# Will this change to a Trainium2 kernel pass its check?

The kernel runs 3 model parts in a row (w2v, aftf, olmo1) on the 8 cores of one Trainium2 chip. It is written with Tile and Bass and kept as a source tree under src/, which a build step joins into one file. The check builds it, runs it in the instruction-level simulator with the race detector on, and compares the outputs with a reference. The source before the change passes.

## The change

~~~diff
--- a/src/schedule.py
+++ b/src/schedule.py
@@ -35,35 +35,37 @@
         w2v_enter.rows_first(K)
         gather(K, "h0_1", "h0_s")
         both = attend.Attend(K, (w2v.A, w2v.B))
-        attend.steps(K, both, 12, qkv.Rest(K, load.project(K) + load.kept(K) + load.after(K) + load.up(K)), head=lambda s: w2v_enter.tiles(K, s))
+        rest = qkv.Rest(K, load.project(K) + load.kept(K) + load.after(K) + load.up(K))
+        attend.steps(K, both, 12, rest, head=lambda s: w2v_enter.tiles(K, s))
         scatter(K, "mixA_d", "mixA_s")
-        attend.steps(K, both, 5, kept=attend.FLIPS)
+        attend.steps(K, both, 5, rest, kept=attend.FLIPS)
         project.matmuls(K, A, aftf_load.rows(K) + olmo1_load.gate_up(K, "up00"))
         project.statistics(K, A)
         project.norm(K, A)
         project.columns(K, A)
         gather(K, "hA_d", "hA_s")
         project.bias(K, A)
-        attend.steps(K, both, 9)
-        scatter(K, "mixB_d", "mixB_s")
+        attend.steps(K, both, 7)
         tables.load(K, ACTF.Gelu_apprx_tanh)
         mlp.run(K, A, range(4), loads=load.down(K) + olmo1_load.vectors(K) + aftf_load.positions(K) + olmo1_load.gate_up(K, "up01"))
         mlp.run(K, A, downs=range(4))
         scatter(K, "pA_d0", "pA_s0")
         mlp.run(K, A, downs=range(4, 8))
         pA = scatter(K, "pA_d1", "pA_s1", later=True)
-        project.matmuls(K, B)
-        project.statistics(K, B)
+        attend.steps(K, both, 4)
         aftf_load.columns(K)
         pA()
+        scatter(K, "mixB_d", "mixB_s")
     with exchange.round_of(K, 5, "x1_d", "hB_d", "mix2_d", "h2_d0", "h2_d1"):
         finish.run(K, A, ("stg2", 0), aftf_load.early(K) + aftf_load.after(K))
         enter.run(K, a["yA"])
         project.columns(K, aftf_groups.ENTER)
         x1 = gather(K, "x1_d", "x1_s", later=True)
+        project.matmuls(K, B)
+        near.weigh(K)
+        project.statistics(K, B)
         project.norm(K, B)
         project.columns(K, B)
-        near.weigh(K)
         near.flip(K)
         olmo1_load.cast(K)
         x1()
--- a/src/w2v/attend.py
+++ b/src/w2v/attend.py
@@ -12,7 +12,7 @@
         yield q - g.spans[b][0], q // 256, q % 256 // 32, (stop - q) // 32
         q = stop
 FLIPS = (4, 6)
-BREAK = 2
+BREAK = 4
 class Attend:
     def __init__(self, K, groups):
         self.K, self.s, self.i = K, None, 0
--- a/src/w2v/enter.py
+++ b/src/w2v/enter.py
@@ -42,10 +42,13 @@
         s.last(s.pe, a["rows0"], a["rows1"], a["ones"], a["ident"], a["xe1"], a["h0_0"], a["wk1"], a["xt0"], a["xt1"], a.pair[2])
         s.last(s.pool, st, a["power"])
         s.free(normal[-1], a["xt0"], a["xt1"], a["xt2"], a["xt3"])
+        s.free(sums, a["sq"], a["xt3"], a["xt4"])
+        for mark in done[0]:
+            s.free(mark, a["h0_0"], a.pair[0])
         for e in (s.act, s.dve):
-            s.last(e, a["h0_0"], a["vec0"], st, a.pair[0], a.pair[3])
+            s.last(e, a["vec0"], st, a.pair[3])
         s.last(s.dve, a["vec1"])
-        s.last(s.act, a["sq"], a["xt3"], a["xt4"], a.pair[2])
+        s.last(s.act, a.pair[2])
 def tiles(K, s):
     nc, a, st = K.nc, K.A, K.A["st1"]
     third = norms.rstd(s, nc, st[:, 4:5, :], EPS, a["power"][:, 0:1], norms.moments(s, nc, st[:, 4, :], D))
--- a/src/w2v/plan.py
+++ b/src/w2v/plan.py
@@ -52,7 +52,7 @@
     "bd1": (68 * KB, (96, 1024), BF16, 0, 13),
     "st1": (62 * KB + 512, (128, 6, 16), F32, 0, 1),
     "stg1": (197 * KB + 768, (128, 2, 16), F32, 4, 13),
-    "att1": (63 * KB, (128, 22, 4), F32, 2, 6),
+    "att1": (63 * KB, (128, 24, 4), F32, 2, 6),
     "zg": (64 * KB, (96, 1024), BF16, 4, 7),
 }
 
--- a/src/w2v/qkv.py
+++ b/src/w2v/qkv.py
@@ -38,9 +38,9 @@
 def parity(cols, odd):
     return cols.rearrange("p (i two) -> p i two", two=2)[:, :, odd]
 class Rest:
-    CHUNKS = {2: (1, 1), 3: (1, 1), 4: (1, 1), 5: (2, 1), 6: (1, 1), 7: (1, 0), 8: (1, 1), 9: (1, 1), 10: (1, 0), 11: (1, 0)}
+    CHUNKS = {2: (1, 1), 3: (1, 1), 4: (1, 1), 5: (2, 1), 6: (1, 1), 7: (1, 0), 12: (3, 0), 13: (0, 1), 14: (0, 1), 15: (0, 1)}
     WARM = {0: 3, 1: 3, 2: 1}
-    NEEDS = (5, 10, 11)
+    NEEDS = (5, 11, 12)
     def __init__(self, K, loads):
         self.K, self.h0, self.h1, self.marks, self.loads = K, K.A["h0_0"], K.A["h0_1"], [], loads
         self.free = {5: [], 7: []}
@@ -52,14 +52,10 @@
         n = self.CHUNKS.get(i, (0, 0))[place]
         for _ in range(n):
             next(self.pieces)
-        if n:
-            s.last(s.pe, self.h0, self.h1, *(K.A[f"w{n}1"] for n in "qkv"))
-            for e in (s.act, s.dve):
-                s.last(e, K.A.pair[2], K.A.pair[3])
         if place and i in self.WARM:
             warm.matmuls(K, K.A.bank(5), self.WARM[i])
             s.last(s.pe, K.A["ident"], K.A.pair[2])
-    def project(self, bank, cols, w, tokens, by, last=True):
+    def project(self, bank, cols, w, tokens, by, block=1):
         ps = self.K.A.bank(bank)[:, cols]
         self.s.pe.wait(*self.free[bank])
         for k in range(8):
@@ -67,8 +63,10 @@
             if k < 7 and k % by == by - 1:
                 yield
         self.full = self.s.pe.tick(step)
+        self.s.last(self.s.pe, self.K.A[w], self.K.A[f"h0_{block}"])
     def ready(self, bank, mark):
         self.free[bank] = [mark]
+        self.s.last(mark[0], self.K.A.pair[bank // 2])
         self.marks.append(mark)
     def all(self):
         K, h0, h1 = self.K, self.h0, self.h1
@@ -98,7 +96,7 @@
         s.last(s.act, vT)
         self.ready(7, valued(K, s, s.act, 5, 5, ps, s.pe.tick(step)))
         yield
-        yield from self.project(7, slice(0, 320), "wq1", lambda k: parity(h0[:, k, :], 0), 3)
+        yield from self.project(7, slice(0, 320), "wq1", lambda k: parity(h0[:, k, :], 0), 3, block=0)
         self.ready(7, queries(K, self.s, "B", 0, 320, seven[:, 0:320], self.full))
         yield
         yield from self.project(7, slice(0, 192), "wq1", lambda k: self.some(k, 0), 8)
~~~

## Review

The diff moves mixB scatter and B matmuls, reshapes Rest.CHUNKS and the last-access marks in src/w2v/qkv.py and enter.py. What does src/schedule.py order around these steps?

~~~text
$ cat -n src/schedule.py | sed -n '1,80p'
1	from src.aftf import enter, mix, near
2	from src.aftf import groups as aftf_groups
3	from src.aftf import load as aftf_load
4	from src.aftf import plan as aftf_plan
5	from src.common import arena, consts, exchange, finish, mlp, project, stores, tables, warm
6	from src.common.context import Kernel
7	from src.common.types import ACTF
8	from src.olmo1 import down, gateup
9	from src.olmo1 import enter as olmo1_enter
10	from src.olmo1 import fold as olmo1_fold
11	from src.olmo1 import load as olmo1_load
12	from src.olmo1 import plan as olmo1_plan
13	from src.w2v import attend, load, qkv
14	from src.w2v import enter as w2v_enter
15	from src.w2v import config as w2v
16	from src.w2v import plan as w2v_plan
17	from src.w2v.groups import GROUP
18	PLAN = {**consts.PLAN, **w2v_plan.PLAN, **aftf_plan.PLAN, **olmo1_plan.PLAN}
19	def run(tc, ins, outs):
20	    nc = tc.nc
21	    with nc.sbuf_tensor("arena", [128, arena.SIZE // 4], arena.F32) as slab:
22	        K = Kernel(tc, ins, outs, arena.Arena(nc, slab, PLAN))
23	        with tc.manual_schedule():
24	            stages(K)
25	def stages(K):
26	    a, load_ = K.A, K.stream.issue
27	    A, B, (C, D), P = GROUP["A"], GROUP["B"], aftf_groups.STRIPES, aftf_groups.PROJECT
28	    load_(K, "first", load.first(K))
29	    load.entered(K)
30	    consts.make(K)
31	    qkv.zeros(K)
32	    load_(K, "late_rows", load.late_rows(K))
33	    K.read_rank()
34	    with exchange.round_of(K, 6, "h0_1", "mixA_d", "mixB_d", "hA_d", "pA_d0", "pA_d1"):
35	        w2v_enter.rows_first(K)
36	        gather(K, "h0_1", "h0_s")
37	        both = attend.Attend(K, (w2v.A, w2v.B))
38	        attend.steps(K, both, 12, qkv.Rest(K, load.project(K) + load.kept(K) + load.after(K) + load.up(K)), head=lambda s: w2v_enter.tiles(K, s))
39	        scatter(K, "mixA_d", "mixA_s")
40	        attend.steps(K, both, 5, kept=attend.FLIPS)
41	        project.matmuls(K, A, aftf_load.rows(K) + olmo1_load.gate_up(K, "up00"))
42	        project.statistics(K, A)
43	        project.norm(K, A)
44	        project.columns(K, A)
45	        gather(K, "hA_d", "hA_s")
46	        project.bias(K, A)
47	        attend.steps(K, both, 9)
48	        scatter(K, "mixB_d", "mixB_s")
49	        tables.load(K, ACTF.Gelu_apprx_tanh)
50	        mlp.run(K, A, range(4), loads=load.down(K) + olmo1_load.vectors(K) + aftf_load.positions(K) + olmo1_load.gate_up(K, "up01"))
51	        mlp.run(K, A, downs=range(4))
52	        scatter(K, "pA_d0", "pA_s0")
53	        mlp.run(K, A, downs=range(4, 8))
54	        pA = scatter(K, "pA_d1", "pA_s1", later=True)
55	        project.matmuls(K, B)
56	        project.statistics(K, B)
57	        aftf_load.columns(K)
58	        pA()
59	    with exchange.round_of(K, 5, "x1_d", "hB_d", "mix2_d", "h2_d0", "h2_d1"):
60	        finish.run(K, A, ("stg2", 0), aftf_load.early(K) + aftf_load.after(K))
61	        enter.run(K, a["yA"])
62	        project.columns(K, aftf_groups.ENTER)
63	        x1 = gather(K, "x1_d", "x1_s", later=True)
64	        project.norm(K, B)
65	        project.columns(K, B)
66	        near.weigh(K)
67	        near.flip(K)
68	        olmo1_load.cast(K)
69	        x1()
70	        gather(K, "hB_d", "hB_s")
71	        project.bias(K, B)
72	        warm.run(K, 5)
73	        mix.run(K, aftf_load.late(K) + olmo1_load.gate_up(K, "gate00"))
74	        scatter(K, "mix2_d", "mix2_s")
75	        fold = olmo1_fold.Fold(K, 0)
76	        olmo1_fold.steps(K, fold, 8)
77	        mlp.run(K, B, (0, 1))
78	        project.matmuls(K, P, aftf_load.mlp(K) + olmo1_load.gate_up(K, "gate01"))
79	        project.statistics(K, P)
80	        project.norm(K, P)
~~~

src/schedule.py lines 38 to 47 run 12, 5 and 9 attention steps (26), and the change runs 12, 5, 7 and 4 (28). What does src/w2v/attend.py do per step, with BREAK and FLIPS?

~~~text
$ cat -n src/w2v/attend.py | sed -n '1,80p'
1	from src.common.section import section
2	from src.common.types import ACTF, ALU, AX
3	from src.w2v.config import BLOCK
4	from src.w2v.load import BV
5	def units(g, b):
6	    q0, n = g.spans[b]
7	    return [(g, b, e, q0 + 128 * i, 128 * i) for i in range(n // 128) for e in range(2)] + [(g, b, None, q0 + n - 64, n - 64)]
8	def pieces(g, b):
9	    q, end = g.spans[b][0], sum(g.spans[b])
10	    while q < end:
11	        stop = min(end, (q // 256 + 1) * 256)
12	        yield q - g.spans[b][0], q // 256, q % 256 // 32, (stop - q) // 32
13	        q = stop
14	FLIPS = (4, 6)
15	BREAK = 2
16	class Attend:
17	    def __init__(self, K, groups):
18	        self.K, self.s, self.i = K, None, 0
19	        first, second = ([u for b in range(2) for u in units(g, b)] for g in groups)
20	        self.todo = first + [None] * BREAK + second
21	        self.exps, self.scaled, self.flipped, self.copied, self.mixed = [], [], [], [], []
22	    def into(self, s):
23	        self.s = s
24	    def ends(self, i):
25	        if not 0 <= i < len(self.todo) or not self.todo[i]:
26	            return False
27	        after = self.todo[i + 1] if i + 1 < len(self.todo) else None
28	        return not after or after[:2] != self.todo[i][:2]
29	    def at(self, i):
30	        return self.todo[i] if 0 <= i < len(self.todo) else None
31	    def step(self, rest=None):
32	        K, s, i, n = self.K, self.s, self.i, len(self.todo)
33	        if self.at(i - 4):
34	            self.copied.append(copy(K, s, self.todo[i - 4], i - 4, *self.flipped[i - 4]))
35	        elif 0 <= i - 4 < n:
36	            self.copied.append(self.copied[-1])
37	        if rest:
38	            rest.go(s, i, 0)
39	        if self.at(i):
40	            self.exps.append(weigh(K, s, self.todo[i], i, self.exps[-2:-1], [m for m, _ in self.flipped[i - 4 : i - 3]]))
41	        elif i < n:
42	            self.exps.append(self.exps[-1])
43	        if rest:
44	            rest.go(s, i, 1)
45	        if self.at(i - 3):
46	            self.flipped.append(flip(K, s, i - 3, FLIPS[(i - 3) % 2], self.scaled[i - 3], self.copied[-2:-1]))
47	        elif 0 <= i - 3 < n:
48	            self.flipped.append((self.flipped[-1][0], FLIPS[(i - 3) % 2]))
49	        if self.at(i - 1):
50	            self.scaled.append(scale(K, s, i - 1, self.exps[i - 1]))
51	        elif 0 <= i - 1 < n:
52	            self.scaled.append(self.scaled[-1])
53	        if self.ends(i - 4):
54	            self.mixed.append(mix(K, s, *self.todo[i - 4][:2], self.copied[-2:], self.mixed[-1:]))
55	        self.i += 1
56	def weigh(K, s, unit, i, pair_free, p_free):
57	    nc, a = K.nc, K.A
58	    g, b, e, q0, _ = unit
59	    q, pair, p, att = a["q" + g.name], a.pair[i % 2], a[f"p{i % 4}"], a["att1"]
60	    st = att[:, i, :]
61	    s.pe.wait(*pair_free)
62	    for half in range(2):
63	        c = BLOCK * b + 320 * half
64	        for e1 in (0, 1) if e is None else (e,):
65	            rows, kT = slice(64 * e1, 64 * e1 + 64), a[f"kT{e1}"]
66	            out, cols = (pair[rows, half, 0:320], slice(q0, q0 + 64)) if e is None else (pair[:, half, 0:320], slice(q0, q0 + 128))
67	            step = nc.tensor.matmul(out, lhsT=q[:, cols], rhs=kT[:, c : c + 320], start=True, stop=True)
68	    s.dve.wait(s.pe.tick(step))
69	    top = s.dve.tick(nc.vector.tensor_reduce(out=st[:, 0:1], in_=pair[:, :, 0:320], axis=AX.XY, op=ALU.max, negate=True))
70	    s.act.wait(top, *p_free)
71	    out = p[:, :].rearrange("p (h c) -> p h c", h=2)
72	    s.last(s.pe, q, a["kT0"], a["kT1"])
73	    s.last(s.act, pair, att, p)
74	    return s.act.tick(nc.scalar.activation(out=out, in_=pair[:, :, 0:320], func=ACTF.Exp, bias=st[:, 0:1], scale=1.0, accum_out=st[:, 1:2]))
75	def scale(K, s, i, ready):
76	    nc, p, att = K.nc, K.A[f"p{i % 4}"], K.A["att1"]
77	    st = att[:, i, :]
78	    s.dve.wait(ready)
79	    s.dve.wait(s.dve.tick(nc.vector.reciprocal(st[:, 2:3], st[:, 1:2])))
80	    s.last(s.dve, p, att)
~~~

Which remaining lines of src/w2v/attend.py, if any, place tiles, marks and waits for the rest of the steps?

~~~text
$ cat -n src/w2v/attend.py | sed -n '81,160p'
81	    return s.dve.tick(nc.vector.tensor_scalar(out=p[:, :], in0=p[:, :], scalar1=st[:, 2:3], scalar2=None, op0=ALU.mult))
82	def flip(K, s, i, bank, ready, bank_free):
83	    nc, p, ps = K.nc, K.A[f"p{i % 4}"], K.A.half(bank)
84	    s.pe.wait(ready, *bank_free)
85	    for r in range(5):
86	        step = nc.tensor.transpose(ps[:, 128 * r : 128 * r + 128], p[:, 128 * r : 128 * r + 128], K.A["ident"][:, :])
87	    s.last(s.pe, p, K.A["ident"], K.A.pair[bank // 2])
88	    return s.pe.tick(step), bank
89	def copy(K, s, unit, i, ready, bank):
90	    nc, a = K.nc, K.A
91	    _, b, e, _, c = unit
92	    cols = a.half(bank)[:, 0:640].rearrange("p (r t) -> p r t", r=5)
93	    clock, put = (s.dve, nc.vector.tensor_copy) if i % 4 == 3 else (s.act, nc.scalar.copy)
94	    clock.wait(ready)
95	    for e1 in (0, 1) if e is None else (e,):
96	        pT, n = a[f"pT{2 * b + e1}"], 64 if e is None else 128
97	        step = put(pT[:, :, c : c + n], cols[:, :, 64 * e1 : 64 * e1 + 64] if e is None else cols)
98	        s.last(clock, pT, a.pair[bank // 2])
99	    return clock.tick(step)
100	def mix(K, s, g, b, ready, bank_free):
101	    nc, a, n = K.nc, K.A, g.spans[b][1]
102	    out, mixed = a.bank(5)[:, 0:n], a[f"mix{g.name}_s"]
103	    s.pe.wait(*ready, *bank_free)
104	    for r in range(5):
105	        for e in range(2):
106	            rows, pT = slice(64 * e, 64 * e + 64), a[f"pT{2 * b + e}"]
107	            step = nc.tensor.matmul(out[rows, :], lhsT=a["v"][:, 5 * b + r, rows], rhs=pT[:, r, 0:n], start=r == 0, stop=r == 4)
108	            s.last(s.pe, pT, a["v"])
109	    s.dve.wait(s.pe.tick(step))
110	    for c, h, s0, ns in pieces(g, b):
111	        dst, src = mixed[:, s0 : s0 + ns, 32 * h : 32 * h + 32], out[:, c : c + 32 * ns].rearrange("p (s i) -> p s i", i=32)
112	        step = nc.vector.tensor_scalar(out=dst, in0=src, scalar1=a["vec1"][:, BV : BV + 1], scalar2=None, op0=ALU.add)
113	    s.last(s.dve, mixed, a["vec1"], a.pair[2])
114	    return s.dve.tick(step)
115	def steps(K, attend, n, rest=None, kept=FLIPS[:1], head=None):
116	    with section(K, f"attend{attend.i}") as s:
117	        if head:
118	            head(s)
119	        attend.into(s)
120	        for _ in range(n):
121	            attend.step(rest)
122	    assert len(attend.copied) == len(attend.flipped) or attend.flipped[-1][1] in kept, "the transposes of a paused unit would be lost"
~~~

The change reshapes Rest.CHUNKS and the last marks. How many pieces does Rest yield in src/w2v/qkv.py?

~~~text
$ cat -n src/w2v/qkv.py | sed -n '1,80p'
1	from src.common import warm
2	from src.common.types import ACTF, ALU
3	from src.w2v.config import BLOCK
4	from src.w2v.load import BK, BQ
5	def features(K, ps, w, cols):
6	    for k in range(8):
7	        step = K.nc.tensor.matmul(ps, lhsT=K.A[w][:, k, :], rhs=cols(k), start=k == 0, stop=k == 7)
8	    return step
9	def values(K, ps, cols):
10	    for k in range(8):
11	        step = K.nc.tensor.matmul(ps, lhsT=cols(k), rhs=K.A["wv1"][:, k, :], start=k == 0, stop=k == 7)
12	    return step
13	def zeros(K):
14	    for e in range(2):
15	        K.nc.gpsimd.memset(K.A[f"kT{e}"][64 - 64 * e : 128 - 64 * e, :], 0.0)
16	def keys(K, s, clock, c, n, ps, full):
17	    nc = K.nc
18	    clock.wait(full)
19	    for e in range(2):
20	        kT, rows = K.A[f"kT{e}"], slice(64 * e, 64 * e + 64)
21	        out, bias = kT[rows, c : c + n], K.A["vec0"][rows, BK : BK + 1]
22	        if clock is s.act:
23	            step = nc.scalar.activation(out=out, in_=ps[rows, :], func=ACTF.Identity, bias=bias)
24	        else:
25	            step = nc.vector.tensor_scalar(out=out, in0=ps[rows, :], scalar1=bias, scalar2=None, op0=ALU.add)
26	        s.last(clock, kT, K.A["vec0"])
27	    return clock.tick(step)
28	def queries(K, s, g, c, n, ps, full):
29	    q, b = K.A["q" + g], K.A["vec0"][:, BQ : BQ + 1]
30	    s.dve.wait(full)
31	    s.last(s.dve, q, K.A["vec0"])
32	    return s.dve.tick(K.nc.vector.tensor_scalar(out=q[:, c : c + n], in0=ps, scalar1=b, scalar2=0.125, op0=ALU.add, op1=ALU.mult))
33	def valued(K, s, clock, t, n, ps, full):
34	    clock.wait(full)
35	    s.last(clock, K.A["v"])
36	    copy = K.nc.scalar.copy if clock is s.act else K.nc.vector.tensor_copy
37	    return clock.tick(copy(K.A["v"][:, t : t + n, :], ps.rearrange("p (t f) -> p t f", f=128)))
38	def parity(cols, odd):
39	    return cols.rearrange("p (i two) -> p i two", two=2)[:, :, odd]
40	class Rest:
41	    CHUNKS = {2: (1, 1), 3: (1, 1), 4: (1, 1), 5: (2, 1), 6: (1, 1), 7: (1, 0), 8: (1, 1), 9: (1, 1), 10: (1, 0), 11: (1, 0)}
42	    WARM = {0: 3, 1: 3, 2: 1}
43	    NEEDS = (5, 10, 11)
44	    def __init__(self, K, loads):
45	        self.K, self.h0, self.h1, self.marks, self.loads = K, K.A["h0_0"], K.A["h0_1"], [], loads
46	        self.free = {5: [], 7: []}
47	        self.pieces = self.all()
48	    def go(self, s, i, place):
49	        K, self.s = self.K, s
50	        if not place and i in self.NEEDS:
51	            s.pe.wait(*self.marks)
52	        n = self.CHUNKS.get(i, (0, 0))[place]
53	        for _ in range(n):
54	            next(self.pieces)
55	        if n:
56	            s.last(s.pe, self.h0, self.h1, *(K.A[f"w{n}1"] for n in "qkv"))
57	            for e in (s.act, s.dve):
58	                s.last(e, K.A.pair[2], K.A.pair[3])
59	        if place and i in self.WARM:
60	            warm.matmuls(K, K.A.bank(5), self.WARM[i])
61	            s.last(s.pe, K.A["ident"], K.A.pair[2])
62	    def project(self, bank, cols, w, tokens, by, last=True):
63	        ps = self.K.A.bank(bank)[:, cols]
64	        self.s.pe.wait(*self.free[bank])
65	        for k in range(8):
66	            step = self.K.nc.tensor.matmul(ps, lhsT=self.K.A[w][:, k, :], rhs=tokens(k), start=k == 0, stop=k == 7)
67	            if k < 7 and k % by == by - 1:
68	                yield
69	        self.full = self.s.pe.tick(step)
70	    def ready(self, bank, mark):
71	        self.free[bank] = [mark]
72	        self.marks.append(mark)
73	    def all(self):
74	        K, h0, h1 = self.K, self.h0, self.h1
75	        first, rest = (lambda k: h1[:, :, 80 * k : 80 * k + 64]), (lambda k: h1[:, :, 80 * k + 64 : 80 * k + 80])
76	        five, seven = K.A.bank(5), K.A.bank(7)
77	        yield from self.project(7, slice(0, 512), "wk1", first, 2)
78	        K.stream.put(K, self.s, self.loads, self.full)
79	        self.ready(7, keys(K, self.s, self.s.act, BLOCK, 512, seven, self.full))
80	        yield
~~~

What do the remaining lines of src/w2v/qkv.py yield after the first projections?

~~~text
$ cat -n src/w2v/qkv.py | sed -n '81,150p'
81	        yield from self.project(5, slice(0, 128), "wk1", rest, 8)
82	        yield
83	        yield from self.project(5, slice(128, 320), "wq1", lambda k: self.some(k, 1), 8)
84	        keys(K, self.s, self.s.dve, BLOCK + 512, 128, five[:, 0:128], self.full)
85	        self.ready(5, queries(K, self.s, "A", 320, 192, five[:, 128:320], self.full))
86	        yield
87	        yield from self.project(7, slice(0, 512), "wv1", first, 2)
88	        self.transposed(7, seven, 0, 512)
89	        yield
90	        yield from self.project(5, slice(0, 128), "wv1", rest, 8)
91	        self.transposed(5, five[:, 0:128], 512, 128)
92	        yield
93	        s, vT, ps = self.s, K.A["vT"], K.A.half(7)[:, 0:640]
94	        s.pe.wait(*self.free[5], *self.free[7])
95	        for t in range(5):
96	            step = K.nc.tensor.transpose(ps[:, 128 * t : 128 * t + 128], vT[:, 128 * t : 128 * t + 128], K.A["ident"][:, :])
97	        s.last(s.pe, vT, K.A["ident"])
98	        s.last(s.act, vT)
99	        self.ready(7, valued(K, s, s.act, 5, 5, ps, s.pe.tick(step)))
100	        yield
101	        yield from self.project(7, slice(0, 320), "wq1", lambda k: parity(h0[:, k, :], 0), 3)
102	        self.ready(7, queries(K, self.s, "B", 0, 320, seven[:, 0:320], self.full))
103	        yield
104	        yield from self.project(7, slice(0, 192), "wq1", lambda k: self.some(k, 0), 8)
105	        yield
106	        yield from self.project(7, slice(192, 320), "wq1", lambda k: h1[:, 6:8, 80 * k : 80 * k + 64], 8)
107	        yield
108	        yield from self.project(7, slice(320, 448), "wq1", rest, 8)
109	        self.ready(7, queries(K, self.s, "B", 320, 448, seven[:, 0:448], self.full))
110	        yield
111	    def some(self, k, odd):
112	        return self.h1[:, 0:6, 80 * k : 80 * k + 64].rearrange("p r (i two) -> p r i two", two=2)[:, :, :, odd]
113	    def transposed(self, bank, ps, c, n):
114	        self.s.act.wait(self.full)
115	        self.ready(bank, self.s.act.tick(self.K.nc.scalar.copy(self.K.A["vT"][:, c : c + n], ps)))
~~~

Rest yields 18 pieces in src/w2v/qkv.py lines 77 to 110. Hazards: step 12 may read qB without a wait; bank 4 may meet the mlp; att1 grows. Does src/common/section.py add any order of its own?

~~~text
$ cat -n src/common/section.py | sed -n '1,80p'
1	from contextlib import contextmanager
2	ENGINES = ("tensor", "scalar", "vector", "gpsimd")
3	def whole(t):
4	    return t[tuple(slice(None) for _ in t.shape)]
5	class Clock:
6	    def __init__(self, section, engine, sem):
7	        self.section, self.engine, self.sem, self.n, self.seen = section, engine, sem, 0, {}
8	    def tick(self, step):
9	        step.then_inc(self.sem, 1)
10	        self.n += 1
11	        return self, self.n
12	    def wait(self, *marks):
13	        for clock, n in marks:
14	            if clock.section is self.section and self.seen.get(clock, 0) < n:
15	                self.seen[clock] = n
16	                self.engine.wait_ge(clock.sem, n)
17	class Section:
18	    def __init__(self, nc, sems, done):
19	        self.done, self.at_end, self.loads = done, {}, {}
20	        self.sp = Clock(self, nc.sync, None)
21	        self.clocks = [Clock(self, getattr(nc, e), sem) for e, sem in zip(ENGINES, sems)]
22	        self.pe, self.act, self.dve, self.pool = self.clocks
23	    def free(self, mark, *tensors):
24	        self.done.setdefault((mark[0].sem, mark[1]), []).extend(map(whole, tensors))
25	    def last(self, clock, *tensors):
26	        for t in tensors:
27	            self.at_end[clock, t.name] = t
28	    def close(self):
29	        for (clock, _), t in self.at_end.items():
30	            self.free((clock, clock.n), t)
31	        for c in self.clocks:
32	            if c.n:
33	                self.done.setdefault((c.sem, c.n), [])
34	@contextmanager
35	def section(K, name):
36	    done = {}
37	    with K.nc.named_scope(name), K.tc.tile_critical(name=name, done=done):
38	        s = Section(K.nc, K.sems, done)
39	        yield s
40	        s.close()
~~~

src/common/section.py line 14 drops marks of other sections. The diff shows att1 growing from 22 to 24. Where does src/w2v/plan.py place att1 and qB, and in which phases?

~~~text
$ cat -n src/w2v/plan.py | sed -n '1,70p'
1	from src.common.types import BF16, F32
2	KB = 1024
3	PLAN = {
4	    **{f"xt{t}": ((46 + 2 * t) * KB, (128, 1024), BF16, 0, 0) for t in range(5)},
5	    "xe1": (56 * KB, (80, 1024), BF16, 0, 0),
6	    "sq": (33 * KB, (128, 4, 1024), BF16, 0, 0),
7	    "h0_s": (58 * KB, (128, 8, 80), BF16, 0, 1),
8	    "h0_0": (0, (128, 8, 640), BF16, 0, 2),
9	    "h0_1": (10 * KB, (128, 8, 640), BF16, 0, 2),
10	    "wq1": (121 * KB, (128, 8, 128), BF16, 0, 2),
11	    "wk1": (123 * KB, (128, 8, 128), BF16, 0, 2),
12	    "wv1": (125 * KB, (128, 8, 128), BF16, 0, 2),
13	    "vT": (190 * KB, (128, 640), BF16, 1, 2),
14	    "qA": (135 * KB, (128, 512), BF16, 0, 6),
15	    "qB": (136 * KB, (128, 768), BF16, 0, 6),
16	    "kT0": (137 * KB + 512, (128, 1280), BF16, 0, 5),
17	    "kT1": (159 * KB, (128, 1280), BF16, 0, 5),
18	    "v": (140 * KB, (128, 10, 128), BF16, 0, 6),
19	    "p0": (142 * KB + 512, (128, 640), BF16, 2, 6),
20	    "p1": (142 * KB + 1792, (128, 640), BF16, 2, 6),
21	    "p2": (142 * KB + 3072, (128, 640), BF16, 2, 6),
22	    "p3": (142 * KB + 4352, (128, 640), BF16, 2, 6),
23	    **{f"pT{i}": ((181 * KB, 147 * KB + 512)[i // 2] + 4480 * (i % 2), (128, 5, 448), BF16, 2, 6) for i in range(4)},
24	    "wo1": (70 * KB, (128, 8, 1024), BF16, 0, 7),
25	    "wup1": (86 * KB, (128, 8, 512), BF16, 0, 9),
26	    "wdn1": (94 * KB, (128, 4, 1024), BF16, 0, 11),
27	    "xA": (102 * KB, (64, 1024), F32, 0, 8),
28	    "xB": (106 * KB, (96, 1024), F32, 0, 13),
29	    "xAb": (110 * KB, (64, 1024), BF16, 0, 5),
30	    "xBb": (112 * KB, (96, 1024), BF16, 0, 7),
31	    "mixA_s": (114 * KB, (128, 8, 64), BF16, 2, 4),
32	    "mixA_d": (115 * KB, (128, 8, 64), BF16, 0, 4),
33	    "mixB_s": (116 * KB, (128, 8, 96), BF16, 3, 7),
34	    "mixB_d": (117 * KB + 512, (128, 8, 96), BF16, 0, 7),
35	    "hA_s": (121 * KB, (128, 8, 64), BF16, 4, 6),
36	    "hB_s": (122 * KB, (128, 8, 96), BF16, 7, 9),
37	    "hA_d": (127 * KB, (128, 8, 512), BF16, 0, 6),
38	    "hB_d": (143 * KB, (128, 8, 768), BF16, 7, 9),
39	    "hidA": (159 * KB, (128, 4, 512), BF16, 6, 6),
40	    "hidB": (159 * KB, (128, 4, 768), BF16, 9, 11),
41	    **{f"pA_s{h}": (165 * KB + 4096 * h, (128, 8, 256), BF16, 6, 8) for h in range(2)},
42	    **{f"pA_d{h}": (173 * KB + 4096 * h, (128, 8, 256), BF16, 0, 8) for h in range(2)},
43	    **{f"pB_s{h}": (181 * KB + 6144 * h, (128, 8, 384), BF16, 11, 13) for h in range(2)},
44	    **{f"pB_d{h}": (143 * KB + 6144 * h, (128, 8, 384), BF16, 11, 13) for h in range(2)},
45	    "yA": (193 * KB, (64, 1024), BF16, 8, 10),
46	    "yB": (195 * KB, (96, 1024), BF16, 13, 14),
47	    "rows0": (22 * KB, (1, 2304), BF16, 0, 0),
48	    "rows1": (27 * KB, (1, 2688), BF16, 0, 1),
49	    "vec0": (198 * KB + 576, (128, 18), F32, 0, 2),
50	    "vec1": (197 * KB, (128, 40), F32, 0, 13),
51	    "bo1": (66 * KB, (1, 1024), BF16, 0, 7),
52	    "bd1": (68 * KB, (96, 1024), BF16, 0, 13),
53	    "st1": (62 * KB + 512, (128, 6, 16), F32, 0, 1),
54	    "stg1": (197 * KB + 768, (128, 2, 16), F32, 4, 13),
55	    "att1": (63 * KB, (128, 22, 4), F32, 2, 6),
56	    "zg": (64 * KB, (96, 1024), BF16, 4, 7),
57	}
~~~

The phases of att1 and qB stand in the plan; qB lies at 136 KB. Do the spans of groups A and B in src/w2v put unit 12 on group B, block 0, column 0?

~~~text
$ grep -rnE 'spans|BLOCK|GROUP|^[AB] =|Group' src/w2v
src/w2v/config.py:4:BLOCK, BLOCKS, TOKENS = 640, 2, 1280
src/w2v/config.py:7:class Group:
src/w2v/config.py:10:    spans: tuple
src/w2v/config.py:17:A = Group("A", ((1, 2), (513, 2)), ((0, 320), (320, 192)))
src/w2v/config.py:18:B = Group("B", ((0, 2), (512, 2), (1024, 1)), ((0, 320), (320, 448)))
src/w2v/groups.py:10:GROUP = {"A": names(A, (5, 7)), "B": names(B, (4, 5))}
src/w2v/enter.py:8:GROUPS = ((0, 1), (2, 3), (4,))
src/w2v/enter.py:92:    c, n = 256 * g, 128 * len(GROUPS[g])
src/w2v/enter.py:118:    c, n = 256 * g, 128 * len(GROUPS[g])
src/w2v/enter.py:122:    n = 128 * len(GROUPS[g])
src/w2v/enter.py:125:    c, n = 256 * g, 128 * len(GROUPS[g])
src/w2v/enter.py:129:    n = 64 * len(GROUPS[g])
src/w2v/attend.py:3:from src.w2v.config import BLOCK
src/w2v/attend.py:6:    q0, n = g.spans[b]
src/w2v/attend.py:9:    q, end = g.spans[b][0], sum(g.spans[b])
src/w2v/attend.py:12:        yield q - g.spans[b][0], q // 256, q % 256 // 32, (stop - q) // 32
src/w2v/attend.py:63:        c = BLOCK * b + 320 * half
src/w2v/attend.py:101:    nc, a, n = K.nc, K.A, g.spans[b][1]
src/w2v/qkv.py:3:from src.w2v.config import BLOCK
src/w2v/qkv.py:79:        self.ready(7, keys(K, self.s, self.s.act, BLOCK, 512, seven, self.full))
src/w2v/qkv.py:84:        keys(K, self.s, self.s.dve, BLOCK + 512, 128, five[:, 0:128], self.full)
~~~

The config spans give A 5 plus 3 units and B 5 plus 7, so with BREAK at 4 unit 12 is B, block 0, column 0. Bank 4 and the pairs matter because the transposes of one unit, flipped[20], stay pending over the mlp in the changed order. Which banks do the mlp matmuls take in src/common/mlp.py?

~~~text
$ cat -n src/common/mlp.py | sed -n '1,70p'
1	from src.common.section import section
2	from src.common.types import ACTF
3	def chunks(T):
4	    n = 8 if 8 * T <= 512 else 4
5	    return [(r, n) for r in range(0, 8, n)]
6	class Banks:
7	    def __init__(self, K, s):
8	        self.K, self.s, self.i, self.emptied = K, s, 0, []
9	    def take(self, n):
10	        self.s.pe.wait(*self.emptied[-2:-1] if self.i > 1 else ())
11	        self.i += 1
12	        return self.K.A.bank(6 + (self.i - 1) % 2)[:, 0:n]
13	    def give(self, mark):
14	        self.emptied.append(mark)
15	        return mark
16	def up(K, s, p, banks, tiles):
17	    nc, a, T = K.nc, K.A, p.T
18	    h, w, hid = a[p.hd], a[p.wup], a[p.hid]
19	    for j in tiles:
20	        for r0, nr in chunks(T):
21	            ps = banks.take(nr * T)
22	            for k in range(8):
23	                cols = h[:, r0 : r0 + nr, T * k : T * k + T]
24	                mm = nc.tensor.matmul(ps, lhsT=w[:, k, 128 * j : 128 * j + 128], rhs=cols, start=k == 0, stop=k == 7)
25	            s.act.wait(s.pe.tick(mm))
26	            b, out = a[p.vec][:, p.bup + j : p.bup + j + 1], hid[:, j, r0 * T : r0 * T + nr * T]
27	            s.last(s.pe, h, w)
28	            s.last(s.act, hid, a[p.vec], a.pair[3])
29	            banks.give(s.act.tick(nc.scalar.activation(out=out, in_=ps, func=ACTF.Gelu_apprx_tanh, bias=b)))
30	            yield
31	def down(K, s, p, banks, tiles, dve=True):
32	    nc, a, T = K.nc, K.A, p.T
33	    w, hid = a[p.wdn], a[p.hid]
34	    s.pe.wait(*banks.emptied[-1:])
35	    for j in tiles:
36	        for r0, nr in chunks(T):
37	            ps = banks.take(nr * T)
38	            for k in range(4):
39	                mm = nc.tensor.matmul(ps, lhsT=w[:, k, 128 * j : 128 * j + 128], rhs=hid[:, k, r0 * T : r0 * T + nr * T], start=k == 0, stop=k == 3)
40	            e, copy = (s.dve, nc.vector.tensor_copy) if dve and banks.i % 2 == 0 else (s.act, nc.scalar.copy)
41	            e.wait(s.pe.tick(mm))
42	            out = a[f"{p.ps}{j // 4}"]
43	            s.last(s.pe, w, hid)
44	            s.last(e, out, a.pair[3])
45	            banks.give(e.tick(copy(out[:, r0 : r0 + nr, T * (j % 4) : T * (j % 4) + T], ps.rearrange("p (s t) -> p s t", t=T))))
46	            yield
47	def run(K, p, ups=(), downs=(), loads=(), dve=True):
48	    a = K.A
49	    with section(K, f"mlp_{p.hid}_{len(ups)}{len(downs)}") as s:
50	        banks = Banks(K, s)
51	        for steps in (up(K, s, p, banks, ups), down(K, s, p, banks, downs, dve)):
52	            for _ in steps:
53	                if banks.i == 1:
54	                    K.stream.put(K, s, loads, (s.pe, 1))
~~~

The mlp takes banks 6 and 7 (src/common/mlp.py line 12), which leaves bank 4 free. For the qB hazard, which entries in lib/concourse describe race detection and uninitialised reads?

~~~text
$ grep -rnE 'race[ _-]?detect|RaceCondition|class .*(Race|Uninit|Conflict)|never[- ]written|unwritten' lib/concourse
(library or docs, not printed)
~~~

lib/concourse/timeline_sim.py has the field check_uninitialized_reads at line 176 and detect_race_conditions at line 197. Which reads does the check at line 176 cover?

~~~text
$ cat -n lib/concourse/timeline_sim.py | sed -n '168,225p'
(library or docs, not printed)
~~~

The check of timeline_sim.py line 176 covers SBUF tensors too, except those whose names begin with an entry of unchecked_reads_of (lines 177 to 178), so an unordered first read of qB can raise before its write is seen. What do the lines near 583 say about a run that stops with such an error?

~~~text
$ cat -n lib/concourse/timeline_sim.py | sed -n '570,625p'
(library or docs, not printed)
~~~

For TimelineSim with race detection, the docstring of simulate (timeline_sim.py lines 582 to 586) ranks a race ahead of an error that follows it; here the unwritten read may happen first. A prior writer of the bytes of qB is not excluded. Does the check stop on the qB read of step 12?

## Verdict

1. The change moves pieces 13 to 18 of Rest to steps 12 to 15 and sets BREAK to 4. Group A has 5 + 3 units, so unit 8 + 4 = 12 is B, block 0, column 0.
2. Before, pieces 13 to 15 ran in steps 8 and 9 and step 10 waited on marks before it read qB.
3. Now step 12 evaluates NEEDS first (qkv.py lines 50 to 51), then runs pieces 13 to 15. The marks held there belong to the earlier section and are dropped (section.py line 14). DVE writes qB after the PE tick (queries). weigh then reads qB[:, 0:128] on PE, waiting only on pair_free, whose mark is old too. Nothing orders the read after the write. This likely fires. The DVE write starts after the PE tick, so the read likely comes first and finds unwritten bytes, ahead of a race report.
4. mlp uses banks 6 and 7 (mlp.py line 12); flipped[20] stays in bank 4, so the assertion holds. Closed.
5. att1 ends at 63 KB + 384 bytes, below zg at 64 KB. Closed.
6. Open: enter.run and finish.run bodies, the stream queue order, and other writers of the bytes of qB.

Forecast: bad read.

## The check

~~~text
tile_stack_w2v_aftf_olmo1.py: 39 modules, 1448 lines
E   concourse.bass_interp.WorkerFailure: Worker process crashed during simulation: 1 (exit code 1), 2 (exit code 1), 3 (exit code 1), 4 (exit code 1), 5 (exit code 1), 6 (exit code 1), 7 (exit code 1), 8 (exit code 1)
E   Worker 1 raised RuntimeError: Attempt to read data for sbuf tensor timed_kernel/qB_114 (id: 27) accessed memory that's uninitialized [len(self.mem_ids) = 154]
E   caused by RuntimeError: in instruction I-950: OpDebugInfo(OpDebugInfoData { op_name: None, tensorizer_id: None, filename: Some("tile_stack_w2v_aftf_olmo1.py"), lineno: Some(925), bass_funcname: Some("w2v_attend__weigh"), kernel_name: Some("test_tile_stack_w2v_aftf_olmo1:timed_kernel/attend12"), 
E   (The other workers' errors are in this exception's `raised`, and on stderr.)
1 failed
~~~

## Finding the cause

The run stopped on the unwritten read of qB in weigh inside attend12. The question is whether waiting on the marks after the pieces of the same step, instead of before them, cures it.

The message names qB, read by weigh in section attend12 before it was written. Unit 12 is group B, block 0, since A has 8 units and BREAK is now 4. The changed CHUNKS entry 12: (3, 0) runs pieces 13 to 15 at place 0 of step 12; the third calls queries, where DVE waits for the PE tick and then writes qB[:, 0:320]. In Rest.go the NEEDS test stands before the loop over the pieces, so its wait sees marks of attend0 alone, which Clock.wait drops as marks of another section. weigh then waits on pair_free, also an old mark, and PE reads qB[:, 0:128] at once. Before the change the queries were taken at step 9 and waited for at step 10. The entry 12: (3, 0) set it off.

~~~diff
--- a/src/w2v/qkv.py
+++ b/src/w2v/qkv.py
@@ -47,11 +47,11 @@
         self.pieces = self.all()
     def go(self, s, i, place):
         K, self.s = self.K, s
-        if not place and i in self.NEEDS:
-            s.pe.wait(*self.marks)
         n = self.CHUNKS.get(i, (0, 0))[place]
         for _ in range(n):
             next(self.pieces)
+        if not place and i in self.NEEDS:
+            s.pe.wait(*self.marks)
         if place and i in self.WARM:
             warm.matmuls(K, K.A.bank(5), self.WARM[i])
             s.last(s.pe, K.A["ident"], K.A.pair[2])
~~~

The kernel likely passes. At step 12 PE waits for the DVE tick of the queries before weigh reads qB. At step 5 the marks are the same before and after its two pieces, and step 11 has no piece, so their waits keep their meaning.

~~~text
tile_stack_w2v_aftf_olmo1.py: 39 modules, 1448 lines
E   concourse.bass_interp.WorkerFailure: Worker process crashed during simulation: 1 (exit code 1), 2 (exit code 1), 3 (exit code 1), 4 (exit code 1), 5 (exit code 1), 6 (exit code 1), 7 (exit code 1), 8 (exit code 1)
E   Worker 1 raised RuntimeError: Attempt to read data for sbuf tensor timed_kernel/xBb_132 (id: 45) accessed memory that's potentially conflicting with
E     - timed_kernel/xC_181 (debug: Some(OpDebugInfo(OpDebugInfoData { op_name: None, tensorizer_id: None, filename: Some("tile_stack_w2v_aftf_olmo1.py"), lineno: Some(415), bass_funcname: Some("common_arena__Arena.__init__"), kernel_name: Some("test_tile_stack_w2v_aftf_olmo1:timed_kernel"), 
E    [len(self.mem_ids) = 154]
E   caused by RuntimeError: in instruction I-1699: OpDebugInfo(OpDebugInfoData { op_name: None, tensorizer_id: None, filename: Some("tile_stack_w2v_aftf_olmo1.py"), lineno: Some(595), bass_funcname: Some("common_project__statistics"), kernel_name: Some("test_tile_stack_w2v_aftf_olmo1:timed_kernel/stats_xB"), 
E   (The other workers' errors are in this exception's `raised`, and on stderr.)
1 failed
~~~

The qB read is cured; now stats_xB reads xBb, whose bytes xC last wrote. Where does src/aftf/plan.py place xC and what else lives from stage 8 on?

~~~text
$ cat -n src/aftf/plan.py | sed -n '1,50p'
1	from src.common.types import BF16, F32
2	KB = 1024
3	PLAN = {
4	    "pos": (42 * KB, (128, 4, 512), BF16, 6, 9),
5	    "nearT": (156 * KB + 256, (128, 1280), BF16, 0, 10),
6	    "wq2": (22 * KB, (128, 8, 128), BF16, 8, 10),
7	    "wk2": (24 * KB, (128, 8, 128), BF16, 8, 10),
8	    "wv2": (20 * KB, (128, 8, 128), BF16, 8, 10),
9	    "wup2": (26 * KB, (128, 8, 512), BF16, 8, 14),
10	    "wdn2": (34 * KB, (128, 4, 1024), BF16, 8, 14),
11	    "wo2": (70 * KB, (128, 8, 1024), BF16, 8, 12),
12	    "x1_s": (123 * KB + 512, (128, 8, 64), BF16, 8, 10),
13	    "x1_d": (135 * KB, (128, 8, 512), BF16, 7, 10),
14	    "heT": (62 * KB, (128, 512), BF16, 10, 10),
15	    "hvT": (63 * KB, (128, 512), BF16, 10, 10),
16	    "sig": (64 * KB, (128, 512), BF16, 10, 10),
17	    "heN": (65 * KB, (128, 4, 128), BF16, 10, 10),
18	    "hvN": (66 * KB, (128, 4, 128), BF16, 10, 10),
19	    "rden": (114 * KB, (128, 512), F32, 10, 10),
20	    "mix2_s": (119 * KB, (128, 8, 64), BF16, 10, 12),
21	    "mix2_d": (120 * KB, (128, 8, 64), BF16, 10, 12),
22	    "xC": (110 * KB, (64, 1024), F32, 8, 15),
23	    "zg2": (205 * KB, (64, 1024), BF16, 8, 15),
24	    **{f"h2_s{h}": (124 * KB + 512 + 512 * h, (128, 8, 32), BF16, 12, 14) for h in range(2)},
25	    **{f"h2_d{h}": ((127 + 4 * h) * KB, (128, 8, 256), BF16, 10, 14) for h in range(2)},
26	    **{f"hid2_{h}": ((155 + 2 * h) * KB, (128, 4, 256), BF16, 14, 14) for h in range(2)},
27	    **{f"p2_{h}_s{j}": ((165 + 8 * h + 2 * j) * KB, (128, 8, 128), BF16, 14, 15) for h in range(2) for j in range(2)},
28	    **{f"p2_{h}_d{j}": ((169 + 8 * h + 2 * j) * KB, (128, 8, 128), BF16, 10, 15) for h in range(2) for j in range(2)},
29	    "y2": (42 * KB, (64, 1024), BF16, 15, 17),
30	    "bo2": (199 * KB, (64, 1024), BF16, 5, 8),
31	    "bd2": (201 * KB, (64, 1024), BF16, 5, 15),
32	    "vec2": (197 * KB + 160, (128, 40), F32, 0, 15),
33	    "rows2": (32 * KB + 256, (1, 4992), BF16, 1, 7),
34	    "stg2": (197 * KB + 512, (128, 3, 16), F32, 4, 15),
35	    "negmax": (198 * KB + 512, (128, 8), F32, 0, 10),
36	    "bkrow": (198 * KB + 128, (1, 128), BF16, 0, 10),
37	}
~~~

Which lines in src write or read xC?

~~~text
$ grep -rnE '"xC"|xC' src
src/aftf/groups.py:4:PROJECT = SimpleNamespace(T=MINE, mix="mix2_d", w="wo2", bias_row=None, halves=(0, 2), xb="xC", x="xC", z="zg2", scratch="stg2", row=1, eps=EPS, after="bd2")
src/aftf/groups.py:8:        wdn="wdn2", ps=f"p2_{h}_s", pd=f"p2_{h}_d", x="xC", y="y2",
src/aftf/plan.py:22:    "xC": (110 * KB, (64, 1024), F32, 8, 15),
src/aftf/enter.py:12:        s.pool.tick(nc.gpsimd.tensor_tensor(out=a["xC"][:, :], in0=x[:, :], in1=a["bo2"][:, :], op=ALU.add))
src/aftf/enter.py:14:        s.last(s.pool, x, a["xC"], a["bo2"], a["power"])
~~~

What does src/aftf/enter.py touch before the moved B matmuls?

~~~text
$ cat -n src/aftf/enter.py | sed -n '1,40p'
1	from src.aftf.config import EPS
2	from src.common import norms
3	from src.common.section import section
4	from src.common.types import ALU
5	def run(K, x):
6	    nc, a = K.nc, K.A
7	    sc = a["stg2"][0:64, 0, :]
8	    with section(K, "enter_aftf") as s:
9	        ready = norms.mean_var(s, nc, sc)
10	        s.dve.wait(norms.rstd(s, nc, sc, EPS, a["power"][0:64, 0:1], ready))
11	        s.dve.tick(norms.normalize(nc, a["zg2"][:, :], x[:, :], sc))
12	        s.pool.tick(nc.gpsimd.tensor_tensor(out=a["xC"][:, :], in0=x[:, :], in1=a["bo2"][:, :], op=ALU.add))
13	        s.last(s.dve, x, a["zg2"], a["stg2"])
14	        s.last(s.pool, x, a["xC"], a["bo2"], a["power"])
~~~

What spans and bytes does src/olmo1/plan.py give near 112 KB?

~~~text
$ cat -n src/olmo1/plan.py | sed -n '1,40p'
1	from src.common.types import BF16, F32
2	KB = 1024
3	AT = {"gate00": 0, "gate01": 8, "up00": 46, "up01": 54, "gate10": 16, "gate11": 86, "up10": 8, "up11": 54}
4	SPAN = {"gate00": (3, 15), "up00": (3, 15), "gate01": (3, 12), "up01": (3, 11), "gate10": (13, 16), "up10": (13, 16), "gate11": (13, 16), "up11": (12, 16)}
5	DOWN = {"dn00": (70, 13), "dn01": (78, 13), "dn10": (165, 16), "dn11": (26, 16)}
6	PLAN = {
7	    **{n: (o * KB, (128, 8, 512), BF16, *SPAN[n]) for n, o in AT.items()},
8	    **{n: (o * KB, (128, 2, 2048), BF16, since, 17) for n, (o, since) in DOWN.items()},
9	    **{f"ft0{i}": ((16 + i) * KB, (128, 512), BF16, 6, 12) for i in range(3)},
10	    **{f"ft1{i}": ((102 + i) * KB, (128, 512), BF16, 9, 16) for i in range(3)},
11	    "z3_s": (67 * KB, (128, 8, 32), BF16, 15, 16),
12	    "z3_d": (135 * KB, (128, 8, 256), BF16, 11, 16),
13	    **{f"hid3_s{q}": ((62 + q) * KB, (128, 2, 256), BF16, 16, 17) for q in range(4)},
14	    "sg0": (193 * KB, (128, 256), F32, 16, 16),
15	    "sg1": (194 * KB, (128, 256), F32, 16, 16),
16	    "y1T": (66 * KB, (128, 256), BF16, 15, 17),
17	    "p3_s0": (102 * KB, (128, 8, 384), BF16, 17, 17),
18	    "p3_s1": (114 * KB, (128, 8, 128), BF16, 17, 17),
19	    "p3_d0": (127 * KB, (128, 8, 384), BF16, 16, 17),
20	    "p3_d1": (133 * KB, (128, 8, 128), BF16, 16, 17),
21	    "y3T0": (67 * KB, (128, 384), BF16, 17, 17),
22	    "y3T1": (66 * KB + 512, (128, 128), BF16, 17, 17),
23	    "y3_0": (121 * KB, (32, 1536), BF16, 17, 17),
24	    "y3_1": (124 * KB, (32, 512), BF16, 17, 17),
25	    "vec3": (197 * KB + 320, (128, 16), F32, 0, 15),
26	    "vec3_b": (197 * KB + 384, (128, 16), BF16, 0, 5),
27	}
~~~

The finish stage also runs before the moved matmuls. What does src/common/finish.py read and write?

~~~text
$ cat -n src/common/finish.py | sed -n '1,60p'
1	from src.common.section import section
2	from src.common.types import ALU
3	def run(K, p, stats=None, loads=()):
4	    nc, a, T, ident = K.nc, K.A, p.T, K.A["ident"]
5	    x, y, rows = a[p.x], a[p.y], slice(p.at, p.at + T)
6	    parts = [a[f"{p.pd}{h}"] for h in range(2)]
7	    with section(K, f"finish_{p.y}{p.at}") as s:
8	        summed = []
9	        for h, (e, copy) in enumerate(((s.dve, nc.vector.tensor_copy), (s.act, nc.scalar.copy))):
10	            ps = a.bank(h)[:, 0 : 4 * T]
11	            for r in range(8):
12	                mm = nc.tensor.matmul(ps, lhsT=ident[:, :], rhs=parts[h][:, r, :], start=r == 0, stop=r == 7)
13	            full = s.pe.tick(mm)
14	            K.stream.put(K, s, () if h else loads, full)
15	            e.wait(full)
16	            summed.append(e.tick(copy(parts[h][:, 0, :], ps)))
17	            s.last(e, parts[h], a.pair[0])
18	        for h in range(2):
19	            ps, cols = a.half(2 + h)[rows, 0:512], slice(512 * h, 512 * h + 512)
20	            s.pe.wait(summed[h])
21	            for j in range(4):
22	                mm = nc.tensor.transpose(ps[:, 128 * j : 128 * j + 128], parts[h][:, 0, T * j : T * j + T], ident[:, :])
23	            s.dve.wait(s.pe.tick(mm))
24	            done = s.dve.tick(nc.vector.tensor_tensor(out=y[rows, cols], in0=x[rows, cols], in1=ps, op=ALU.add))
25	            if stats:
26	                s.dve.wait(done)
27	                s.dve.tick(nc.vector.bn_stats(out=a[stats[0]][rows, stats[1], 2 + 6 * h : 8 + 6 * h], in_=y[rows, cols]))
28	                s.last(s.dve, a[stats[0]])
29	        s.last(s.pe, *parts, ident)
30	        s.last(s.dve, x, y, a.pair[1])
~~~

xC takes 110 to 114 KB from stage 8 and is written by enter.run before the moved B statistics read xBb at 112 KB. Which tensors of src lie in 190 to 197 KB, and is 195 KB free up to stage 12?

~~~text
$ grep -rnE '\(?19[0-6] \* KB|18[0-9] \* KB' src
src/olmo1/plan.py:14:    "sg0": (193 * KB, (128, 256), F32, 16, 16),
src/olmo1/plan.py:15:    "sg1": (194 * KB, (128, 256), F32, 16, 16),
src/w2v/plan.py:13:    "vT": (190 * KB, (128, 640), BF16, 1, 2),
src/w2v/plan.py:23:    **{f"pT{i}": ((181 * KB, 147 * KB + 512)[i // 2] + 4480 * (i % 2), (128, 5, 448), BF16, 2, 6) for i in range(4)},
src/w2v/plan.py:43:    **{f"pB_s{h}": (181 * KB + 6144 * h, (128, 8, 384), BF16, 11, 13) for h in range(2)},
src/w2v/plan.py:45:    "yA": (193 * KB, (64, 1024), BF16, 8, 10),
src/w2v/plan.py:46:    "yB": (195 * KB, (96, 1024), BF16, 13, 14),
~~~

Does src/w2v/load.py reach xBb only through its name in the arena?

~~~text
$ cat -n src/w2v/load.py | sed -n '10,60p'
10	LATE_COLUMNS = ((BV, 0, 1, 1), (GM, 128, 8, 8), (BM, 1152, 8, 8), (BUP, 2176, 1, 4))
11	def first(K):
12	    x, xt = K.ins["w2v_x"], [K.A[f"xt{t}"] for t in range(5)]
13	    t = [(xt[t], xt[t][:, :], x[128 * t : 128 * t + 128, :]) for t in range(5)]
14	    v = {n: vectors.row(K, "rows0", "w2v_" + n, c) for n, c in EARLY.items()}
15	    w = {n: folded(K, f"w{n}1", "w2v_w_" + n) for n in "kqv"}
16	    return [*t[0:4], v["g_a"], v["b_a"], v["b_k"], v["b_q"], t[4], w["k"], w["q"], w["v"]]
17	def entered(K):
18	    nc, x, xe = K.nc, K.ins["w2v_x"], K.A["xe1"]
19	    rank = nc.scalar.partition_id()
20	    nc.scalar.dma_start(out=xe[0:64, :], in_=x[bass.ds(rank * 64 + 640, 64), :])
21	    nc.scalar.dma_start(out=xe[64:80, :], in_=x[bass.ds(rank * 16 + 1152, 16), :])
22	def late_rows(K):
23	    return [vectors.row(K, "rows1", "w2v_" + n, c) for n, c in LATE.items()] + [vectors.row(K, "bo1", "w2v_b_o", 0)]
24	def kept(K):
25	    out = []
26	    for g in (A, B):
27	        t = K.A[f"x{g.name}b"]
28	        for h, (start, step) in enumerate(g.stripes):
29	            out.append((t, t[32 * h : 32 * h + 32, :], rows(K.ins["w2v_x"], start, step, K.rank * 32, 32)))
30	    return out
31	def after(K):
32	    return [(K.A["bd1"], K.A["bd1"][:, :], K.ins["w2v_b_down"][:].unsqueeze(0).broadcast_to([96, 1024]))]
33	def project(K):
34	    return [blocked(K, "wo1", "w2v_w_o")]
35	def up(K):
36	    return [folded(K, "wup1", "w2v_w_up")]
37	def down(K):
38	    return [blocked(K, "wdn1", "w2v_w_down")]
~~~

The grep and the earlier plan reads place nothing at 195 to 197 KB before yB in stage 13, and kept in src/w2v/load.py lines 24 to 30 reaches xBb by name. Does the run pass once xBb lies there up to stage 8?

The message names xBb, read by project.statistics in section stats_xB, with bytes last written through xC. src/w2v/plan.py places xBb at 112 KB for stages 0 to 7, 96 rows of 2 KB each. src/aftf/plan.py places xC at 110 KB with 1024 F32, 4 KB, so it ends at 114 KB, from stage 8. enter.run writes xC on pool (src/aftf/enter.py line 12). Before the change project.statistics(K, B) ran ahead of finish.run and enter.run. The moved line in src/schedule.py puts it after both, so xBb is read once the upper half of xC, at 112 to 114 KB, has been written over its rows 0 to 63. The plan still says 7, so it shows no overlap.

~~~diff
--- a/src/w2v/plan.py
+++ b/src/w2v/plan.py
@@ -27,7 +27,7 @@
     "xA": (102 * KB, (64, 1024), F32, 0, 8),
     "xB": (106 * KB, (96, 1024), F32, 0, 13),
     "xAb": (110 * KB, (64, 1024), BF16, 0, 5),
-    "xBb": (112 * KB, (96, 1024), BF16, 0, 7),
+    "xBb": (195 * KB, (96, 1024), BF16, 0, 8),
     "mixA_s": (114 * KB, (128, 8, 64), BF16, 2, 4),
     "mixA_d": (115 * KB, (128, 8, 64), BF16, 0, 4),
     "mixB_s": (116 * KB, (128, 8, 96), BF16, 3, 7),
~~~

The kernel likely passes. xBb then shares no bytes with another tensor up to stage 8, while wo1, bo1 and mixB_d keep theirs, since wo2 is loaded in mix.run and the plans read show nothing else there in stage 8.

~~~text
tile_stack_w2v_aftf_olmo1.py: 39 modules, 1448 lines
Relative error of output 0 in the simulator: 3.680e-03
Relative error of output 1 in the simulator: 4.888e-03
Relative error of output 2 in the simulator: 5.939e-03
1 passed
~~~

The fix was run again with one part left out at a time (lines of the changed kernel):
- src/w2v/plan.py:30: needed; without it: E   concourse.bass_interp.WorkerFailure: Worker process crashed during simulation: 1 (exit code 1), 2 (exit code 1), 3 (exit code 1), 4 (exit code 1), 5 (exit code 1), 6 (exit code 1), 7 (exit code 1)
- src/w2v/qkv.py:50: not needed, the check passes without it.
- src/w2v/qkv.py:55: needed; without it: E   concourse.bass_interp.WorkerFailure: Worker process crashed during simulation: 1 (exit code 1), 2 (exit code 1), 3 (exit code 1), 4 (exit code 1), 5 (exit code 1), 6 (exit code 1), 7 (exit code 1)

What is left of the fix, which passes:

~~~diff
--- a/src/w2v/plan.py
+++ b/src/w2v/plan.py
@@ -27,7 +27,7 @@
     "xA": (102 * KB, (64, 1024), F32, 0, 8),
     "xB": (106 * KB, (96, 1024), F32, 0, 13),
     "xAb": (110 * KB, (64, 1024), BF16, 0, 5),
-    "xBb": (112 * KB, (96, 1024), BF16, 0, 7),
+    "xBb": (195 * KB, (96, 1024), BF16, 0, 8),
     "mixA_s": (114 * KB, (128, 8, 64), BF16, 2, 4),
     "mixA_d": (115 * KB, (128, 8, 64), BF16, 0, 4),
     "mixB_s": (116 * KB, (128, 8, 96), BF16, 3, 7),
--- a/src/w2v/qkv.py
+++ b/src/w2v/qkv.py
@@ -52,6 +52,8 @@
         n = self.CHUNKS.get(i, (0, 0))[place]
         for _ in range(n):
             next(self.pieces)
+        if not place and i in self.NEEDS:
+            s.pe.wait(*self.marks)
         if place and i in self.WARM:
             warm.matmuls(K, K.A.bank(5), self.WARM[i])
             s.last(s.pe, K.A["ident"], K.A.pair[2])
~~~

## Why

In src/w2v/qkv.py, entry 12: (3, 0) makes DVE write qB[:, 0:320] in step 12, while the NEEDS wait stood ahead of those pieces, so weigh in attend12 read qB on PE without waiting for that write. The first run stopped there; with the wait behind the pieces that error was gone.

The first try forecast a pass from the NEEDS steps alone. The change had also moved project.statistics for B behind enter.run, which writes xC at 110 to 114 KB, over xBb at 112 KB. With xBb at 195 KB the check passed; leaving out either the new wait or the new place failed.

The kernel held where a PE wait stood between the DVE write of the first B queries and weigh reading them, and where xC did not overwrite xBb before its read.

Read before the verdict: src/schedule.py:1-80, src/w2v/attend.py:1-80, src/w2v/attend.py:81-160, src/w2v/qkv.py:1-80, src/w2v/qkv.py:81-150, src/common/section.py:1-80, src/w2v/plan.py:1-70, src/common/mlp.py:1-70, lib/concourse/timeline_sim.py:168-225, lib/concourse/timeline_sim.py:570-625.
